# Will this change to a Trainium2 kernel pass its check?

The kernel runs 3 model parts in a row (loftr, citri, dsdec) on the 8 cores of one Trainium2 chip. It is written with Tile and Bass and kept as a source tree under src/, which a build step joins into one file. The check builds it, runs it in the instruction-level simulator with the race detector on, and compares the outputs with a reference. The source before the change passes.

## The change

~~~diff
--- a/src/citri/plan.py
+++ b/src/citri/plan.py
@@ -1,4 +1,4 @@
-WUP, WDOWN, WSQ, WEX = 12, 16, 23, 25
+WUP, WDOWN, WSQ, WEX = 12, 16, 21, 23
 DENSE = (
     "ones10 vc2 diag wdown vr3 vc3 csb cs turn ub mu2 c2 c2q rs3 pat qs qpad whose "
 )
--- a/src/common/rows.py
+++ b/src/common/rows.py
@@ -29,9 +29,10 @@
         sp.wait_ge(sem, value)
     sp.nop().then_inc(mark, 1)
 def store(k, every, out, send=None):
-    store = k.nc.sync.dma_start(out=out, in_=every, cond=k.pid == 0, max_dma_last_dim=512)
-    if send:
-        order = mybir.DependencyInfo(mybir.DependencyClass.Sync, mybir.DependencyReason.DATA)
-        k.tc.add_manual_dep(store.ins, send.ins.name, order, reason="behind the send")
+    for i in range(0, every.shape[0], 128):
+        store = k.nc.sync.dma_start(out=out[i:i + 128, :], in_=every[i:i + 128, :], cond=k.pid == 0, max_dma_last_dim=512)
+        if send and i == 0:
+            order = mybir.DependencyInfo(mybir.DependencyClass.Sync, mybir.DependencyReason.DATA)
+            k.tc.add_manual_dep(store.ins, send.ins.name, order, reason="behind the send")
     k.tc.no_sync_barrier()
 
--- a/src/dsdec/context.py
+++ b/src/dsdec/context.py
@@ -26,7 +26,7 @@
 def mix(k, n, mark):
     nc, a = k.nc, k.a
     for b in range(4):
-        stream.wait(nc.tensor, k, WUV[b])
+        stream.wait(nc.tensor, k, WUV + b)
     nc.tensor.wait_ge(k.act, n.act)
     nc.tensor.wait_ge(k.dve, n.dve)
     for h in range(16):
--- a/src/dsdec/load.py
+++ b/src/dsdec/load.py
@@ -3,8 +3,8 @@
     return k.a.lat[b][:], k.ins["dsdec_lat_past"][b].rearrange("(p j) c -> p j c", p=128), ()
 def columns_of(k, tile, name, *credits):
     return stream.pieces((tile[:, :, 0:352], k.ins["dsdec_w_" + name].rearrange("(b p) c -> p b c", p=128), credits))
-def values(k, b, *credits):
-    return k.a.wuv[b][:], k.ins["dsdec_w_uv"].rearrange("(b p) h e -> p b (h e)", p=128)[:, b], credits
+def values(k, b):
+    return k.a.wuv[b][:], k.ins["dsdec_w_uv"].rearrange("(b p) h e -> p b (h e)", p=128)[:, b], ()
 def keys(k):
     return k.a.wuk[:], k.ins["dsdec_w_uk"].rearrange("(b p) h e -> p b h e", p=128), ()
 def rotary(k):
@@ -14,10 +14,10 @@
 def latent(k):
     k.nc.sync.dma_start(out=k.a.wkv[:], in_=k.ins["dsdec_w_kv"].rearrange("(b p) c -> p b c", p=128)).then_inc(k.small.latent, 16)
 def third(k):
-    return [*(cache(k, b) for b in range(4, 6)), rotary(k), values(k, 2)]
+    return [rotary(k), *(cache(k, b) for b in range(4, 6)), values(k, 0)]
 def fourth(k):
     o = k.a.wo3[:], k.ins["dsdec_w_o"].rearrange("(b p) c -> p b c", p=128), ()
-    return [values(k, 3), o, *columns_of(k, k.a.wgate, "gate"), *down(k)]
+    return [*(values(k, b) for b in range(1, 4)), o, *columns_of(k, k.a.wgate, "gate")]
 def up(k, pe):
     return columns_of(k, k.a.wupg, "up", (k.pe, pe))
 def down(k):
--- a/src/dsdec/plan.py
+++ b/src/dsdec/plan.py
@@ -1,16 +1,16 @@
-LAT, WUK, WQ, ROT, WUV, WO, WGATE, WUP, WDOWN = (2, 7, 14, 15, 26, 27), 24, 17, 28, (21, 22, 29, 30), 31, 32, 39, 36
+LAT, WUK, WQ, ROT, WUV, WO, WGATE, WUP, WDOWN = (2, 7, 14, 15, 25, 26), 22, 17, 24, 27, 31, 32, 36, 40
 GATE = (
-    "ident eps e2r sq sqb vc2 gl wex wuk x3f x3 x3q r3 r3c ones10 wq3 wkv qn qr turn wukT rot rotT lat4 lat5 latT4 latT5 wuv2 wdown hid2 "
+    "ident eps e2r sq sqb vc2 gl wex wuk x3f x3 x3q r3 r3c ones10 wq3 wkv qn qr turn wukT rot rotT lat4 lat5 latT4 latT5 wuv0 wdown hid2 "
 )
 ATTEND = (
     "wdown hid2 precv gl y0o y1T ones5 ident eps qall qpad kvall latn lsq newg lrs vc3 krt turn latT0 latT1 latT2 latT3 latT4 latT5 rotT newT P smx sown snew dg PT whose pn PTn lat0 lat1 lat2 lat3 lat4 lat5 ctxT wuv0 wuv1 wuv2 "
-    "wuv3 wo3 wgate wupg wdown3 "
+    "wuv3 wo3 wgate wupg "
 )
 PROJECT = (
     "ones5 wo3 mixall "
 )
 MLP = (
-    "ones5 oall x3 xn xnq vc3 xg2 ones11 eps r4 wgate wupg gt ut tt "
+    "wdown3 ones5 oall x3 xn xnq vc3 xg2 ones11 eps r4 wgate wupg gt ut tt "
 )
 DOWN = (
     "ones5 hidall wdown3 "
--- a/src/loftr/plan.py
+++ b/src/loftr/plan.py
@@ -3,6 +3,6 @@
     "ident ones5 ones10 ones11 e0 eps edge x vr1 brow vc1 xh st1 mv1 rs1 hT neg ek kk vv qT sn sd wk wv wq vr2 vr2b vr1b "
 )
 DENSE = (
-    "ident eps e0 x edge vr1b vr2b gl lat0 lat1 lat2 lat3 latT0 latT1 latT2 wuv0 wuv1 wq3 sall sn sd qT neg mixT brow wo x1b ones5 mu1 c1 c1q rs2 h2 gb1 vc1 wmup hid1 wmdown y0c y0o "
+    "ident eps e0 x edge vr1b vr2b gl lat0 lat1 lat2 lat3 latT0 latT1 latT2 wq3 sall sn sd qT neg mixT brow wo x1b ones5 mu1 c1 c1q rs2 h2 gb1 vc1 wmup hid1 wmdown y0c y0o "
 )
 
--- a/src/schedule.py
+++ b/src/schedule.py
@@ -83,9 +83,9 @@
         n = cache.copied(k, n, 1, late[1], late[0], alone=True)
         vectors.vectors(k)
         n = vectors.turn(k, n)
-        n = d = mlp.down(k, n)
+        n = mlp.down(k, n)
         stream.run(k, plan2.WUP, [*load2.up(k), *(load3.cache(k, b) for b in range(2, 4))])
-        stream.run(k, plan2.WDOWN, [load2.down(k, o.pe), *load3.queries(k), *(load3.values(k, b, (k.pe, d.pe)) for b in range(2))])
+        stream.run(k, plan2.WDOWN, [load2.down(k, o.pe), *load3.queries(k)])
         down.bias(k)
         n, ready = conv.edges(k, n)
         n = load2.columns(k, vectors.columns(k, n, 2), 3)
@@ -140,7 +140,7 @@
     a = k.a
     with section(k, "gate", "0123456", plan3.GATE, ("kvs", 1, "kvs"), ("qs", 2, "qs")):
         stream.behind(k, 2)
-        stream.run(k, plan3.LAT[4], load3.third(k))
+        stream.run(k, plan3.ROT, load3.third(k))
         t = cache.turn_keys(k, n, 5)
         n = gate.excite(k, t, lambda n: cache.copy_keys(k, n, 5, t.pe))
         n = down.own(k, n, range(4))
@@ -158,10 +158,11 @@
     with section(k, "attend", "01234567", plan3.ATTEND, ("mixs", 1, "mixs"), ("begun1", 1, "y1r")):
         k.nc.gpsimd.nop().then_inc(k.mark.begun1, 1)
         stream.behind(k, 3)
-        stream.run(k, plan3.WUV[3], load3.fourth(k))
+        stream.run(k, plan3.WUV + 1, load3.fourth(k))
         t = latent.turn(k, n)
         n = p = scores.pack(k, t)
         n = vectors.pad(k, n, k.a.wgate)
+        consts.warm(k, 3, 10)
         n = y = down.parts(k, down.own(k, n, range(4, 6)), 0)
         n = down.gated(k, n, range(2), y.pe)
         n = g = latent.gains(k, n, t.pe)
@@ -182,13 +183,16 @@
         n = vectors.pad(k, n, k.a.wupg, y.pe)
         n = weights.maximum(k, n, 1, v.pe)
         n = b = weights.bias(k, n, 1)
+        consts.warm(k, 2, 8)
         n = f = weights.factors(k, n, 0, e.act)
         n = c = weights.turn(k, n, 0, f.dve)
         n = x = latent.back(k, n, key.dve)
+        consts.warm(k, 4, 10)
         n = y = down.gated(k, n, range(4, 8), y.pe)
         n = e = weights.powers(k, n, 1, b.dve)
         n = out2.turn(k, n, y.dve, k.mark.y1r)
         n = context.context(k, n, 0, (0, 1), ((k.act, c.act), (k.dve, x.dve)))
+        consts.warm(k, 4, 6)
         n = f = weights.factors(k, n, 1, e.act)
         n = c = weights.turn(k, n, 1, f.dve)
         n = context.context(k, n, 0, (2, 3), ())
@@ -220,15 +224,19 @@
             rows.send(k, (out2.places(k, k.y1), k.far.y1, k.sent.y1, ((k.mark.y1r, 1),)))
             k.nc.gpsimd.nop().then_inc(k.mark.rows1, 1)
         k.tc.no_sync_barrier()
+        with solo(k, "y0", k.y0[:, :], a.y0r[:]):
+            rows.landed(k, k.y0, k.far.y0, pieces[0], out.places(k, k.y0), k.own.y0, (k.mark.y0r, 1), k.mark.y0)
+        rows.store(k, k.y0[:, :], k.outs[0][:, :])
         send(0)
         with section(k, "project", "34", plan3.PROJECT, ("os", 1, "os")):
             n = oproj3.oproj(k, n, k.mark.os)
             consts.warm(k, 3, 32)
             close(k, n, "project")
-        with solo(k, "y0", k.y0[:, :], a.y0r[:]):
-            rows.landed(k, k.y0, k.far.y0, pieces[0], out.places(k, k.y0), k.own.y0, (k.mark.y0r, 1), k.mark.y0)
-        rows.store(k, k.y0[:, :], k.outs[0][:, :], send(1))
+        send(1)
+        stream.release(k)
         with section(k, "mlp", "2356", plan3.MLP, ("hid3", 1, "hid3")):
+            stream.behind(k, 4)
+            stream.run(k, plan3.WDOWN, load3.down(k))
             consts.warm(k, 6, 16)
             n = mlp3.norm(k, n)
             n = mlp3.gate(k, n, k.mark.hid3)
~~~

## Review

The change moves stream indices, splits rows.store into 128-row pieces and reorders the y0 landing before send. Which files of src are the likely places of the stream, section and placement code?

~~~text
$ wc -l src/*
    1 src/NAME
  206 src/build.py
    8 src/citri/config.py
   41 src/citri/conv.py
   69 src/citri/down.py
   62 src/citri/gate.py
   24 src/citri/load.py
   27 src/citri/norm.py
   11 src/citri/out.py
   13 src/citri/pair.py
    7 src/citri/plan.py
   29 src/citri/up.py
  104 src/common/arena.py
   48 src/common/consts.py
   17 src/common/cores.py
   25 src/common/exchange.py
    9 src/common/gemm.py
   26 src/common/kernel.py
   39 src/common/norms.py
   10 src/common/ops.py
   36 src/common/rows.py
   10 src/common/sections.py
   25 src/common/softmax.py
   25 src/common/stream.py
    5 src/common/transposes.py
   42 src/dsdec/cache.py
    3 src/dsdec/config.py
   37 src/dsdec/context.py
   16 src/dsdec/down.py
   15 src/dsdec/final.py
   38 src/dsdec/latent.py
   26 src/dsdec/load.py
   45 src/dsdec/mlp.py
   16 src/dsdec/oproj.py
   20 src/dsdec/plan.py
   57 src/dsdec/query.py
   37 src/dsdec/scores.py
   50 src/dsdec/vectors.py
   24 src/dsdec/weights.py
    6 src/loftr/config.py
   71 src/loftr/kv.py
   34 src/loftr/load.py
   62 src/loftr/mlp.py
   44 src/loftr/norm.py
   26 src/loftr/oproj.py
   19 src/loftr/out.py
    7 src/loftr/plan.py
   45 src/loftr/query.py
   22 src/loftr/state.py
    9 src/main.py
  251 src/schedule.py
 1899 total
~~~

The list shows src/common/stream.py, 25 lines, src/common/arena.py, 104 lines, and src/schedule.py, 251 lines, as the likely places. How do stream.run, stream.behind, stream.wait and stream.release number and wait for the loads?

~~~text
$ cat -n src/common/stream.py | sed -n '1,25p'
1	from src.common.kernel import RING
2	def run(k, first, loads):
3	    sp = k.nc.sync
4	    for i, (out, src, credits) in enumerate(loads, first):
5	        if i >= RING:
6	            sp.wait_ge(k.ring[i % RING], 16 * (i // RING))
7	        for sem, value in credits:
8	            sp.wait_ge(sem, value)
9	        sp.dma_start(out=out, in_=src).then_inc(k.ring[i % RING], 16)
10	PIECES = 4
11	def pieces(load):
12	    out, src, credits = load
13	    m = out.shape[1] // PIECES
14	    return [(out[:, i * m:i * m + m], src[:, i * m:i * m + m], () if i else credits) for i in range(PIECES)]
15	def landed(k, i):
16	    return k.ring[i % RING], 16 * (i // RING + 1)
17	def wait(engine, k, i, count=1):
18	    for j in range(count):
19	        engine.wait_ge(*landed(k, i + j))
20	def release(k):
21	    k.tc.no_sync_barrier()
22	    k.nc.gpsimd.nop().then_inc(k.go, 1)
23	    k.tc.no_sync_barrier()
24	def behind(k, i):
25	    k.nc.sync.wait_ge(k.go, i)
~~~

stream.py showed that load i waits for 16*(i//RING) on ring i%RING, a wait demands 16 more, and release increments k.go by one. What order do lines 76 to 155 of schedule.py give the streams?

~~~text
$ cat -n src/schedule.py | sed -n '76,155p'
76	        n = mlp.bias(k, n)
77	        late = []
78	        def more(n, act):
79	            late.extend((n.pe, ((7, 0, (k.act, act), (k.act, n.act - 1)),)))
80	            return cache.turned(k, n, 1, late[1])
81	        n = mlp.norm(k, n, *between(k, 0, (3, 4, (k.act, 0), (k.act, 0))), more)
82	        n = mlp.up(k, n)
83	        n = cache.copied(k, n, 1, late[1], late[0], alone=True)
84	        vectors.vectors(k)
85	        n = vectors.turn(k, n)
86	        n = d = mlp.down(k, n)
87	        stream.run(k, plan2.WUP, [*load2.up(k), *(load3.cache(k, b) for b in range(2, 4))])
88	        stream.run(k, plan2.WDOWN, [load2.down(k, o.pe), *load3.queries(k), *(load3.values(k, b, (k.pe, d.pe)) for b in range(2))])
89	        down.bias(k)
90	        n, ready = conv.edges(k, n)
91	        n = load2.columns(k, vectors.columns(k, n, 2), 3)
92	        n = conv.run(k, n, ready)
93	        c = n.pe
94	        n = norm2.bias(k, vectors.blank(k, n))
95	        k.nc.gpsimd.nop().then_inc(k.mark.begun, 1)
96	        pe, one, two = [], ((6, 4, (k.act, 0), (k.act, n.act + 6)),), []
97	        def fill(i, n):
98	            pe.append(n.pe)
99	            if i == 0:
100	                return out.copy(k, out.turn(k, n), n.pe + 2, (0,))
101	            if i == 1:
102	                return cache.turned(k, n, 2, one)
103	            if i == 2:
104	                n = cache.copied(k, n, 2, one, pe[1], alone=True, halves=(0,))
105	                two.append((7, 6, (k.act, 0), (k.dve, n.dve)))
106	                return n
107	            k.nc.scalar.wait_ge(k.act, n.act)
108	            k.nc.scalar.nop().then_inc(k.mark.norm3, 1)
109	            k.nc.scalar.preload_act_table_set("gelu_apprx_tanh_and_others")
110	            return out.copy(k, cache.turned(k, n, 3, two), pe[0] + 2, (1, 2))
111	        n = norm2.run(k, n, c, fill)
112	        k.nc.vector.wait_ge(k.dve, n.dve)
113	        k.nc.vector.nop().then_inc(k.mark.h3, 1)
114	        h3 = n.dve
115	        n = cache.copied(k, n, 2, one, pe[1], alone=True, halves=(1,))
116	        k.nc.scalar.wait_ge(k.act, n.act)
117	        k.nc.scalar.nop().then_inc(k.mark.y0r, 1)
118	        close(k, n, "dense")
119	    k.tc.no_sync_barrier()
120	    return n, h3, pe[3], two
121	def half(k, n, dve, pe, two):
122	    with section(k, "pair", "012367", plan2.PAIR, ("gate", 3, "e2s psend", "45")):
123	        n = up.run(k, n, True, dve)
124	        n = vectors.gains(k, n, k.a.wq3, 0, 384, *(stream.landed(k, plan3.WQ + i) for i in range(stream.PIECES)))
125	        before = n.act
126	        stream.behind(k, 1)
127	        stream.run(k, plan2.WSQ, [load2.squeeze(k), load3.keys(k), load2.excite(k)])
128	        load3.latent(k)
129	        n = up.run(k, n, False, free=[before - 3 + b for b in range(4)], between=down.rows(k, n, before))
130	        n = cache.copied(k, n._replace(pe=n.pe + 1), 3, two, pe)
131	        n = gate.sums(k, n, k.mark.gate)
132	        m, act = n, n.act
133	        n = down.partial(k, n, range(1), act)
134	        n = gate.squeeze(k, n, k.mark.gate)
135	        n = vectors.gains(k, n, k.a.wkv, 0, 72, (k.small.latent, 16))
136	        n = down.partial(k, n, range(1, 8), act)
137	        close(k, n, "pair")
138	    return n
139	def third(k, n):
140	    a = k.a
141	    with section(k, "gate", "0123456", plan3.GATE, ("kvs", 1, "kvs"), ("qs", 2, "qs")):
142	        stream.behind(k, 2)
143	        stream.run(k, plan3.LAT[4], load3.third(k))
144	        t = cache.turn_keys(k, n, 5)
145	        n = gate.excite(k, t, lambda n: cache.copy_keys(k, n, 5, t.pe))
146	        n = down.own(k, n, range(4))
147	        n = gate.forward(k, n)
148	        n = q = query3.project(k, n)
149	        n = query3.absorb(k, n, q, k.mark.qs, k.mark.kvs)
150	        n = r = cache.rotary(k, n, 0, 2)
151	        n = cache.rotary(k, n, 1, 0, (k.act, q.act))
152	        n = cache.latents(k, n, 4, (5, 1, (k.mark.qs, 2), (k.mark.qs, 2)))
153	        n = cache.latents(k, n, 5, (3, 2, (k.mark.kvs, 1), (k.dve, r.dve)))
154	        n = cache.rotary(k, n, 2, 4)
155	        close(k, n, "gate")
~~~

Lines 76 to 155 showed streams at plan2.WUP, WDOWN, WSQ and plan3.LAT[4], with k.go waits 1 and 2. The releases were not shown there. Which releases, stream starts and stores stand in lines 156 to 232?

~~~text
$ cat -n src/schedule.py | sed -n '156,232p'
156	    return n
157	def fourth(k, n):
158	    with section(k, "attend", "01234567", plan3.ATTEND, ("mixs", 1, "mixs"), ("begun1", 1, "y1r")):
159	        k.nc.gpsimd.nop().then_inc(k.mark.begun1, 1)
160	        stream.behind(k, 3)
161	        stream.run(k, plan3.WUV[3], load3.fourth(k))
162	        t = latent.turn(k, n)
163	        n = p = scores.pack(k, t)
164	        n = vectors.pad(k, n, k.a.wgate)
165	        n = y = down.parts(k, down.own(k, n, range(4, 6)), 0)
166	        n = down.gated(k, n, range(2), y.pe)
167	        n = g = latent.gains(k, n, t.pe)
168	        n = down.gated(k, n, range(2, 4), y.pe)
169	        k.nc.tensor.wait_ge(k.act, p.act)
170	        k.nc.tensor.wait_ge(k.dve, p.dve)
171	        n = scores.past(k, n, 0, range(2))
172	        n = key = latent.sums(k, n, g)
173	        n = u = scores.past(k, n, 0, range(2, 5))
174	        n = weights.maximum(k, n, 0, u.pe)
175	        n = scores.new(k, n, key.dve)
176	        n = b = weights.bias(k, n, 0)
177	        n = e = weights.powers(k, n, 0, b.dve)
178	        n = v = scores.past(k, n, 1, range(5))
179	        n = down.own(k, n, range(6, 8))
180	        n = y = down.parts(k, n, 1)
181	        stream.run(k, plan3.WUP, load3.up(k, y.pe))
182	        n = vectors.pad(k, n, k.a.wupg, y.pe)
183	        n = weights.maximum(k, n, 1, v.pe)
184	        n = b = weights.bias(k, n, 1)
185	        n = f = weights.factors(k, n, 0, e.act)
186	        n = c = weights.turn(k, n, 0, f.dve)
187	        n = x = latent.back(k, n, key.dve)
188	        n = y = down.gated(k, n, range(4, 8), y.pe)
189	        n = e = weights.powers(k, n, 1, b.dve)
190	        n = out2.turn(k, n, y.dve, k.mark.y1r)
191	        n = context.context(k, n, 0, (0, 1), ((k.act, c.act), (k.dve, x.dve)))
192	        n = f = weights.factors(k, n, 1, e.act)
193	        n = c = weights.turn(k, n, 1, f.dve)
194	        n = context.context(k, n, 0, (2, 3), ())
195	        n = context.context(k, n, 1, range(4), ((k.dve, c.dve),))
196	        n = context.copies(k, n, n.pe)
197	        n = context.mix(k, n, k.mark.mixs)
198	        consts.warm(k, 3, 24)
199	        close(k, n, "attend")
200	    return n
201	def run(k):
202	    a = k.a
203	    pieces = [len(rows.sends(places[0])) for places in (out.places(k, k.y0), out2.places(k, k.y1))]
204	    n = first(k)
205	    state.gather(k)
206	    n, *two = second(k, n)
207	    pair.norm(k, lambda arm: rows.arm_sends(k, arm, out.places(k, k.y0), k.far.y0, k.sent.y0, ((k.mark.y0r, 1),)), k.y0[:, :], a.y0r[:])
208	    stream.release(k)
209	    with exchange.together(k.tc, gate.gather(k), *query3.scatter(k)) as send:
210	        n = half(k, n, *two)
211	        send(0)
212	        stream.release(k)
213	        pair.parts(k, n)
214	        n = third(k, n)
215	        send(1, 2)
216	    stream.release(k)
217	    with exchange.together(k.tc, oproj3.gather_mix(k), oproj3.gather_o(k), mlp3.gather_hidden(k), down3.gather(k)) as send:
218	        n = fourth(k, n)
219	        with solo(k, "rows1", k.y1[:, :], a.y1r[:]):
220	            rows.send(k, (out2.places(k, k.y1), k.far.y1, k.sent.y1, ((k.mark.y1r, 1),)))
221	            k.nc.gpsimd.nop().then_inc(k.mark.rows1, 1)
222	        k.tc.no_sync_barrier()
223	        send(0)
224	        with section(k, "project", "34", plan3.PROJECT, ("os", 1, "os")):
225	            n = oproj3.oproj(k, n, k.mark.os)
226	            consts.warm(k, 3, 32)
227	            close(k, n, "project")
228	        with solo(k, "y0", k.y0[:, :], a.y0r[:]):
229	            rows.landed(k, k.y0, k.far.y0, pieces[0], out.places(k, k.y0), k.own.y0, (k.mark.y0r, 1), k.mark.y0)
230	        rows.store(k, k.y0[:, :], k.outs[0][:, :], send(1))
231	        with section(k, "mlp", "2356", plan3.MLP, ("hid3", 1, "hid3")):
232	            consts.warm(k, 6, 16)
~~~

Releases stand at schedule.py lines 208, 212 and 216, so the added behind(k, 4) meets the added release after send(1). How are tiles placed in arena.py?

~~~text
$ cat -n src/common/arena.py | sed -n '1,80p'
1	from src.common.ops import BF, F32
2	BASE, END = 16640, 229344
3	BANKS = 8
4	def lay(base, *items):
5	    out = {}
6	    for name, shape, dtype in items:
7	        size = 4 if dtype == F32 else 2
8	        for n in shape[1:]:
9	            size *= n
10	        out[name] = (base, shape, dtype)
11	        base += -(-size // 32) * 32
12	    return out, base
13	CONST = [
14	    ("ident", [128, 128], BF), ("ones5", [128, 128], BF), ("ones10", [128, 128], BF), ("ones11", [128, 128], BF),
15	    ("e0", [128, 184], BF), ("edge", [128, 4], F32), ("eps", [128, 4], F32), ("brow", [128, 4, 512], BF),
16	    ("vr1", [8, 128], BF), ("vr1b", [20, 128], BF), ("vc1", [128, 28], F32), ("vr2", [88, 128], BF), ("vr2b", [57, 128], BF), ("vc2", [128, 145], F32),
17	    ("vr3", [36, 128], BF), ("vc3", [128, 36], F32), ("turn", [64, 64], BF),
18	    ("whose", [96, 2, 6], BF), ("cs", [64, 2], F32), ("csb", [64, 2], BF),
19	]
20	ACT1 = [
21	    ("x", [128, 2, 512], BF), ("xh", [128, 2, 512], BF), ("st1", [128, 2, 6], F32), ("mv1", [128, 2, 2], F32), ("rs1", [128, 2], F32),
22	    ("hT", [128, 4, 192], BF), ("neg", [128, 2, 512], F32), ("ek", [128, 2, 512], BF), ("kk", [128, 2, 512], BF), ("vv", [128, 2, 4, 129], BF),
23	    ("ssend", [128, 4, 65], BF), ("sall", [128, 8, 260], BF), ("sn", [128, 4, 128], BF), ("sd", [128, 4, 128], BF),
24	    ("qT", [128, 4, 184], BF), ("mixT", [128, 4, 184], BF), ("x1b", [128, 4, 184], BF), ("c1", [128, 4, 184], BF), ("c1q", [128, 4, 184], BF),
25	    ("mu1", [128, 184], F32), ("rs2", [128, 184], F32), ("h2", [128, 4, 185], BF), ("gb1", [128, 8], F32), ("hid1", [128, 8, 184], BF),
26	]
27	KEEP = [("y0c", [128, 4, 184], BF), ("y0o", [128, 4, 128], BF), ("y0r", [128, 2, 512], BF)]
28	ACT2 = [
29	    ("ub", [128, 8, 128], BF), ("c2", [128, 8, 128], BF), ("c2q", [128, 8, 128], BF), ("mu2", [128, 128], F32), ("rs3", [128, 128], F32),
30	    ("h3", [128, 8, 129], BF), ("gb2", [128, 8], F32), ("h3p", [128, 8, 129], BF),
31	    ("hid2", [128, 8, 2, 132], BF), ("pat", [128, 14], BF), ("precv", [128, 8, 128], BF), ("ysb", [128, 8], BF),
32	    ("e2s", [128, 121], BF), ("e2r", [128, 8, 121], BF), ("sq", [128, 4], F32), ("sqb", [128, 1], BF), ("gl", [128, 3, 8], F32),
33	    ("y1T", [128, 8, 128], BF), ("y1r", [128, 1024], BF),
34	]
35	ACT3 = [
36	    ("x3f", [128, 8, 48], F32), ("x3", [128, 8, 48], BF), ("x3q", [128, 8, 48], BF), ("r3", [128, 48], F32), ("r3c", [48, 1], F32),
37	    ("qn", [128, 2, 48], BF), ("qr", [64, 2, 48], BF), ("qs", [128, 8, 10, 6], BF), ("qall", [128, 8, 10, 6], BF), ("qpad", [128, 5, 6, 32], BF),
38	    ("kvs", [48, 72], BF), ("kvall", [6, 8, 72], BF), ("latn", [6, 512], BF), ("lsq", [128, 24], BF), ("newg", [128, 4, 6], F32), ("lrs", [128, 6], F32), ("krt", [64, 6], BF),
39	    ("newT", [128, 5, 6], BF), ("P", [96, 2, 512], BF), ("smx", [96, 2, 6], F32), ("sown", [96, 2, 3], F32), ("snew", [96, 2], F32), ("dg", [96, 2, 96], BF), ("PT", [128, 2, 4, 96], BF), ("pn", [96, 2, 6], BF), ("PTn", [6, 2, 96], BF), ("ctxT", [128, 4, 96], BF),
40	    ("y2T", [128, 16, 48], BF), *((f"y2r{q}", [48, 512], BF) for q in range(4)), ("rotT", [64, 6, 512], BF),
41	]
42	PSEND = [("psend", [128, 8, 128], BF)]
43	ACT3B = [
44	    ("mixs", [128, 16, 6], BF), ("mixall", [128, 8, 96], BF), ("os", [128, 2, 48], BF), ("oall", [128, 8, 96], BF),
45	    ("xn", [128, 16, 48], F32), ("xnq", [128, 16, 48], BF), ("xg2", [128, 16, 48], BF), ("r4", [128, 48], F32),
46	    ("gt", [128, 3, 48], F32), ("tt", [128, 3, 48], F32), ("ut", [128, 3, 48], F32), ("hid3", [128, 3, 48], BF), ("fs", [128, 96], BF),
47	]
48	W1 = [("wk", [128, 4, 512], BF), ("wv", [128, 4, 512], BF), ("wq", [128, 4, 512], BF), ("wo", [128, 4, 512], BF)]
49	W1B = [("wdown", [128, 8, 1024], BF)]
50	W1C = [("wupg", [128, 16, 384], BF)]
51	W2 = [("wmup", [128, 4, 1024], BF), ("wmdown", [128, 8, 512], BF)]
52	W2B = [(f"wuv{b}", [128, 2048], BF) for b in range(4)]
53	W3 = [("wup", [128, 8, 1024], BF)]
54	W3B = [("wgate", [128, 16, 384], BF), ("hidall", [128, 8, 144], BF), ("fall", [128, 8, 96], BF)]
55	W4 = [(f"latT{b}", [128, 4, 512], BF) for b in range(3)]
56	DIAG = [("diag", [128, 8, 11, 128], BF)]
57	DIAGB = [*((f"latT{b}", [128, 4, 512], BF) for b in range(3, 6)), ("wo3", [128, 16, 256], BF)]
58	LATE = [("wdown3", [128, 24, 256], BF)]
59	OWN = [("wq3", [128, 16, 384], BF), ("wsq", [128, 8, 128], BF), ("wex", [128, 1024], BF), *((f"lat{b}", [128, 4, 512], BF) for b in range(6)),
60	       ("rot", [128, 6, 4, 64], BF),
61	       ("wkv", [128, 16, 72], BF), ("wuk", [128, 4, 2, 128], BF), ("wukT", [128, 2, 512], BF)]
62	def plan():
63	    spots, marks = {}, {}
64	    def put(mark, base, items, room=None):
65	        got, end = lay(base, *items)
66	        assert room is None or end <= base + room, (mark, end - base, room)
67	        spots.update(got)
68	        marks[mark] = end
69	        return end
70	    a = put("const", BASE, CONST)
71	    b = max(put("act1", a, ACT1), put("act3", a, ACT3))
72	    c = put("keep", b, KEEP)
73	    d = put("act2", c, ACT2)
74	    put("psend", spots["c2"][0], PSEND, 2048)
75	    put("act3b", c, ACT3B, 12832)
76	    e = put("w1", d, W1)
77	    put("w1b", d, W1B, e - d)
78	    put("w1c", d, W1C, e - d)
79	    f = put("w2", e, W2)
80	    put("w2b", e, W2B, f - e)
~~~

arena.py lays wuv over the wmup and wmdown area. The stream order in dsdec/load.py and its lists is only partly visible in the change. What do third, fourth, up, down, queries and keys return, line by line?

~~~text
$ cat -n src/dsdec/load.py | sed -n '1,26p'
1	from src.common import stream
2	def cache(k, b):
3	    return k.a.lat[b][:], k.ins["dsdec_lat_past"][b].rearrange("(p j) c -> p j c", p=128), ()
4	def columns_of(k, tile, name, *credits):
5	    return stream.pieces((tile[:, :, 0:352], k.ins["dsdec_w_" + name].rearrange("(b p) c -> p b c", p=128), credits))
6	def values(k, b, *credits):
7	    return k.a.wuv[b][:], k.ins["dsdec_w_uv"].rearrange("(b p) h e -> p b (h e)", p=128)[:, b], credits
8	def keys(k):
9	    return k.a.wuk[:], k.ins["dsdec_w_uk"].rearrange("(b p) h e -> p b h e", p=128), ()
10	def rotary(k):
11	    return k.a.rot[:], k.ins["dsdec_rot_past"].rearrange("b (p j) c -> p b j c", p=128), ()
12	def queries(k):
13	    return stream.pieces((k.a.wq3[:], k.ins["dsdec_w_q"].rearrange("(b p) c -> p b c", p=128), ()))
14	def latent(k):
15	    k.nc.sync.dma_start(out=k.a.wkv[:], in_=k.ins["dsdec_w_kv"].rearrange("(b p) c -> p b c", p=128)).then_inc(k.small.latent, 16)
16	def third(k):
17	    return [*(cache(k, b) for b in range(4, 6)), rotary(k), values(k, 2)]
18	def fourth(k):
19	    o = k.a.wo3[:], k.ins["dsdec_w_o"].rearrange("(b p) c -> p b c", p=128), ()
20	    return [values(k, 3), o, *columns_of(k, k.a.wgate, "gate"), *down(k)]
21	def up(k, pe):
22	    return columns_of(k, k.a.wupg, "up", (k.pe, pe))
23	def down(k):
24	    w = k.ins["dsdec_w_down"].rearrange("(r i) c -> i r c", r=8)
25	    t = k.a.wdown3[:].rearrange("p (r o) c -> p r o c", o=3)
26	    return [*((t[:, :, o, :], w[128 * o:128 * o + 128], ()) for o in range(2)), (t[0:96, :, 2, :], w[256:352], ())]
~~~

load.py showed 3 wdown3 loads. WUV is used in context.py line 29 as a tuple, which the change turns into WUV + b. The numbering closes. The PSUM banks of the added warm matmuls are still open. What bank does consts.warm write, and with what wait or count?

~~~text
$ cat -n src/common/consts.py | sed -n '1,48p'
1	import math
2	import concourse.bass as bass
3	import numpy as np
4	from src.common import transposes
5	from src.common.ops import AF, OP
6	from src.loftr.config import EPS, EPS_MIX, NP, ROWS, SMALL
7	def fixed(k, n):
8	    nc, a = k.nc, k.a
9	    for t, v in ((a.ones5[:], 1 / 512), (a.brow[:], 0.0), (a.e0[:], 0.0)):
10	        nc.vector.memset(t, v).then_inc(k.dve, 1)
11	    nc.vector.wait_ge(k.dve, n.dve + 3)
12	    for t, v in ((a.e0[0:1, :], 1.0), *((a.eps[:, i:i + 1], v) for i, v in enumerate((EPS, EPS_MIX, EPS_MIX * SMALL, math.log(SMALL))))):
13	        nc.vector.memset(t, v).then_inc(k.dve, 1)
14	    nc.gpsimd.memset(a.ident[:], 0.0).then_inc(k.pool, 1)
15	    nc.gpsimd.wait_ge(k.pool, n.pool + 1)
16	    nc.gpsimd.affine_select(out=a.ident[:], in_=a.ident[:], compare_op=OP.not_equal, fill=1.0, base=0, pattern=[[-1, 128]], channel_multiplier=1).then_inc(k.pool, 1)
17	    nc.gpsimd.memset(a.hT[:, :, NP:], 0.0).then_inc(k.pool, 1)
18	    return n._replace(dve=n.dve + 8, pool=n.pool + 3)
19	def means(k, n):
20	    for t, v in ((k.a.ones10[:], 1 / 1024), (k.a.ones11[:], 1 / 2048)):
21	        k.nc.vector.memset(t, v).then_inc(k.dve, 1)
22	    return n._replace(dve=n.dve + 2)
23	def warm(k, bank, count):
24	    for i in range(count):
25	        k.nc.tensor.matmul(k.a.f32(bank)[:, 0:128], k.a.ones5[:], k.a.ones5[:], start=True, stop=True)
26	def edges(k, engine, pid):
27	    table = np.ones((8, 128, 4), np.float32)
28	    own = np.zeros(256, np.float32)
29	    for first, count, before, after in ROWS:
30	        own[first + before:first + count - after] = 1
31	    table[:, :, 0] = own[:128]
32	    table[:, :64, 1] = table[:, 64:, 1] = own[128:192]
33	    table[0, :, 2] = 0
34	    table[7, :, 3] = 0
35	    masks = k.nc.inline_tensor(table, name="masks")
36	    engine.dma_start(out=k.a.edge[:], in_=masks[bass.ds(pid, 1), :, :].rearrange("o p f -> (o p) f")).then_inc(k.small.edge, 16)
37	def rows(engine, sem, tile, vectors):
38	    at = 0
39	    for v in vectors:
40	        flat = v.rearrange("(r c) -> r c", c=128) if len(v.shape) == 1 else v.rearrange("j (b c) -> (j b) c", c=128)
41	        engine.dma_start(out=tile[at:at + flat.shape[0], :], in_=flat).then_inc(sem, 16)
42	        at += flat.shape[0]
43	def turn(k, n, rows, count, bank, out):
44	    nc, a = k.nc, k.a
45	    transposes.turn(k, bank, ((rows[0:count, :], 0),)).then_inc(k.pe, 1)
46	    nc.scalar.wait_ge(k.pe, n.pe + 1)
47	    nc.scalar.activation(out=out, in_=a.bf(bank)[:, 0:count], func=AF.Copy).then_inc(k.act, 1)
48	    return n._replace(pe=n.pe + 1, act=n.act + 1)
~~~

warm writes columns 0 to 127 of the given bank with no wait and no increment. The four added warms in attend hit banks 3, 2, 4 and 4. Which banks do latent.turn, sums and back use, and who reads them?

~~~text
$ cat -n src/dsdec/latent.py | sed -n '1,38p'
1	from src.common.gemm import product
2	from src.common.ops import AF, OP, spread
3	from src.common import transposes
4	from src.dsdec.config import VEC
5	def turn(k, n):
6	    kv = k.a.kvall[:].rearrange("b r c -> b (r c)")
7	    transposes.turn(k, 0, ((kv[:, c * 128:min(c * 128 + 128, 576)], c * 6) for c in range(5))).then_inc(k.pe, 1)
8	    return n._replace(pe=n.pe + 1)
9	def gains(k, n, pe):
10	    nc, a = k.nc, k.a
11	    nc.scalar.wait_ge(k.pe, pe)
12	    nc.scalar.activation(out=a.lsq[:], in_=a.bf(0)[:, 0:24], func=AF.Square).then_inc(k.act, 1)
13	    nc.vector.wait_ge(k.act, n.act + 1)
14	    lat = a.bf(0)[:, 0:24].rearrange("p (c b) -> p c b", c=4)
15	    nc.vector.tensor_tensor(a.newg[:], lat, spread(a.vc3[:, VEC["g_c"]:VEC["g_c"] + 4], 2, 6), OP.mult).then_inc(k.dve, 1)
16	    nc.vector.tensor_copy(a.krt[:], a.bf(0)[0:64, 24:30]).then_inc(k.dve, 1)
17	    return n._replace(act=n.act + 1, dve=n.dve + 2)
18	def sums(k, n, g):
19	    nc, a = k.nc, k.a
20	    nc.tensor.wait_ge(k.act, g.act)
21	    product(k, a.f32(1)[:, 0:6], ((a.ones5[:], a.lsq[:, c * 6:c * 6 + 6]) for c in range(4))).then_inc(k.pe, 1)
22	    nc.tensor.wait_ge(k.dve, g.dve)
23	    nc.tensor.matmul(a.f32(2)[0:64, 0:6], a.turn[:], a.krt[:], start=True, stop=True).then_inc(k.pe, 1)
24	    nc.scalar.wait_ge(k.pe, n.pe + 1)
25	    nc.scalar.activation(out=a.lrs[:], in_=a.f32(1)[:, 0:6], func=AF.Ln, bias=a.eps[:, 1:2]).then_inc(k.act, 1)
26	    nc.scalar.wait_ge(k.act, n.act + 1)
27	    nc.scalar.activation(out=a.lrs[:], in_=a.lrs[:], func=AF.Exp, scale=-0.5).then_inc(k.act, 1)
28	    nc.vector.wait_ge(k.pe, n.pe + 2)
29	    nc.vector.tensor_copy(a.newT[0:64, 4, :], a.f32(2)[0:64, 0:6]).then_inc(k.dve, 1)
30	    nc.vector.wait_ge(k.act, n.act + 2)
31	    nc.vector.tensor_tensor(a.newT[:, 0:4, :], a.newg[:], spread(a.lrs[:], 1, 4), OP.mult).then_inc(k.dve, 1)
32	    return n._replace(pe=n.pe + 2, act=n.act + 2, dve=n.dve + 2)
33	def back(k, n, dve):
34	    k.nc.tensor.wait_ge(k.dve, dve)
35	    transposes.turn(k, 3, ((k.a.newT[:, c, :], c * 128) for c in range(4))).then_inc(k.pe, 1)
36	    k.nc.vector.wait_ge(k.pe, n.pe + 1)
37	    k.nc.vector.tensor_copy(k.a.latn[:], k.a.bf(3)[0:6, 0:512]).then_inc(k.dve, 1)
38	    return n._replace(pe=n.pe + 1, dve=n.dve + 1)
~~~

latent.turn writes bank 0, sums writes banks 1 and 2 with vector reading bank 2, back writes bank 3 with vector reading it. Which banks do scores.pack, past and new write, and who reads them?

~~~text
$ cat -n src/dsdec/scores.py | sed -n '1,37p'
1	from src.common.gemm import product
2	from src.common.ops import AX, OP
3	BANKS, NEW = (4, 7), 3
4	def pack(k, n):
5	    for h, (copy, sem) in enumerate(((k.nc.vector.tensor_copy, k.dve), (k.nc.scalar.copy, k.act))):
6	        src = k.a.qall[:].rearrange("p r (c h) b -> p h c b r", h=2)[:, h]
7	        copy(k.a.qpad[:].rearrange("p c b (r h) -> p h c b r", h=2)[:, h, :, :, 0:8], src).then_inc(sem, 1)
8	    return n._replace(act=n.act + 1, dve=n.dve + 1)
9	def span(k, t):
10	    return k.a.f32(BANKS[t])[0:96, :]
11	def new_span(k, t):
12	    return k.a.snew[:, t:t + 1]
13	def past(k, n, t, parts):
14	    nc, a = k.nc, k.a
15	    for c in parts:
16	        for i in range(3):
17	            b, p = 3 * t + i, 128 if c < 4 else 64
18	            keys = a.latT[b][:, c, :] if c < 4 else a.rotT[:, b, :]
19	            ins = nc.tensor.matmul(span(k, t)[32 * i:32 * i + 32], a.qpad[0:p, c, b, :], keys, start=c == 0, stop=c == 4)
20	    if parts[-1] == 4:
21	        ins.then_inc(k.pe, 1)
22	        n = n._replace(pe=n.pe + 1)
23	    return n
24	def new(k, n, keys):
25	    nc, a = k.nc, k.a
26	    nc.tensor.wait_ge(k.dve, keys)
27	    for t in range(2):
28	        s = slice(3 * t, 3 * t + 3)
29	        pieces = [(a.qpad[0:p, c, s, :].rearrange("p b r -> p (b r)"), a.newT[0:p, c, s]) for c, p in enumerate((128, 128, 128, 128, 64))]
30	        ins = product(k, a.f32(NEW)[0:96, s], pieces)
31	    ins.then_inc(k.pe, 1)
32	    nc.vector.wait_ge(k.pe, n.pe + 1)
33	    own = a.whose[:, 0, 0:3].unsqueeze(1).broadcast_to([96, 2, 3])
34	    nc.vector.tensor_tensor(a.sown[:], a.f32(NEW)[0:96, 0:6].rearrange("p (t i) -> p t i", t=2), own, OP.mult).then_inc(k.dve, 1)
35	    nc.vector.wait_ge(k.dve, n.dve + 1)
36	    nc.vector.tensor_reduce(a.snew[:], a.sown[:], AX.X, OP.add).then_inc(k.dve, 1)
37	    return n._replace(pe=n.pe + 1, dve=n.dve + 2)
~~~

scores span for t=0 is bank 4 and for t=1 bank 7; scores.new uses bank 3 with vector reading it. What reads bank 4 in weights, and what does the tensor engine wait on?

~~~text
$ cat -n src/dsdec/weights.py | sed -n '1,24p'
1	from src.common import softmax
2	from src.dsdec.config import SCALE
3	from src.dsdec.scores import span
4	def maximum(k, n, t, pe):
5	    return softmax.maximum(k, n, span(k, t), k.a.smx[:, t, :], pe)
6	def bias(k, n, t):
7	    return softmax.bias(k, n, k.a.snew[:, t:t + 1], k.a.smx[:, t, :], SCALE)
8	def powers(k, n, t, dve):
9	    return softmax.powers(k, n, span(k, t), k.a.P[:, t, :], k.a.snew[:, t:t + 1], k.a.smx[:, t, :], SCALE, dve)
10	def factors(k, n, t, act):
11	    a = k.a
12	    return softmax.factors(k, n, a.smx[:, t, :], act, (a.dg[:, t, :], a.ident[0:96, 0:96]), (a.pn[:, t, :], a.whose[:, t, :]))
13	def turn(k, n, t, dve):
14	    nc, a = k.nc, k.a
15	    bank = a.f32(2 + t)
16	    nc.tensor.wait_ge(k.dve, dve)
17	    for j in range(4):
18	        nc.tensor.matmul(bank[:, j * 96:j * 96 + 96], a.P[:, t, j * 128:j * 128 + 128], a.dg[:, t, :], start=True, stop=True)
19	    nc.tensor.matmul(bank[0:6, 384:480], a.pn[:, t, :], a.ident[0:96, 0:96], start=True, stop=True).then_inc(k.pe, 1)
20	    engine, copy, sem = ((nc.scalar, nc.scalar.copy, k.act), (nc.vector, nc.vector.tensor_copy, k.dve))[t]
21	    engine.wait_ge(k.pe, n.pe + 1)
22	    copy(a.PT[:, t].rearrange("p j c -> p (j c)"), bank[:, 0:384]).then_inc(sem, 1)
23	    copy(a.PTn[:, t, :], bank[0:6, 384:480]).then_inc(sem, 1)
24	    return n._replace(pe=n.pe + 1, **({"dve": n.dve + 2} if t else {"act": n.act + 2}))
~~~

powers reads bank 4 through the span, turn writes bank 2 for t=0 and bank 3 for t=1, and the tensor engine waits on f.dve. Which engine reads in softmax.powers, and does factors carry that act count into its dve count?

~~~text
$ cat -n src/common/softmax.py | sed -n '1,25p'
1	from src.common.ops import AF, AX, OP
2	def maximum(k, n, src, stats, pe):
3	    k.nc.vector.wait_ge(k.pe, pe)
4	    k.nc.vector.reduce_max(stats[:, 0:1], src, AX.X).then_inc(k.dve, 1)
5	    return n._replace(dve=n.dve + 1)
6	def bias(k, n, apart, stats, scale):
7	    k.nc.vector.wait_ge(k.dve, n.dve)
8	    k.nc.vector.tensor_scalar(stats[:, 1:2], stats[:, 0:1], apart, -scale, OP.max, OP.mult).then_inc(k.dve, 1)
9	    return n._replace(dve=n.dve + 1)
10	def powers(k, n, src, out, apart, stats, scale, dve):
11	    act = k.nc.scalar
12	    act.wait_ge(k.dve, dve)
13	    act.activation(out=out, in_=src, func=AF.Exp, scale=scale, bias=stats[:, 1:2], accum_out=stats[:, 2:3]).then_inc(k.act, 1)
14	    act.activation(out=stats[:, 3:4], in_=apart, func=AF.Exp, scale=scale, bias=stats[:, 1:2]).then_inc(k.act, 1)
15	    return n._replace(act=n.act + 2)
16	def factors(k, n, stats, act, diagonal, own):
17	    v = k.nc.vector
18	    v.wait_ge(k.act, act)
19	    v.tensor_tensor(stats[:, 4:5], stats[:, 2:3], stats[:, 3:4], OP.add).then_inc(k.dve, 1)
20	    v.wait_ge(k.dve, n.dve + 1)
21	    v.reciprocal(stats[:, 5:6], stats[:, 4:5]).then_inc(k.dve, 1)
22	    v.wait_ge(k.dve, n.dve + 2)
23	    v.tensor_scalar(diagonal[0], diagonal[1], stats[:, 5:6], None, OP.mult).then_inc(k.dve, 1)
24	    v.tensor_scalar(own[0], own[1], stats[:, 5:6], stats[:, 3:4], OP.mult, OP.mult).then_inc(k.dve, 1)
25	    return n._replace(dve=n.dve + 4)
~~~

factors on vector waits for powers' act count, and turn 0 makes the tensor engine wait on f.dve, so bank 4 scores are read before the later warms. Which banks do context.context, copies and mix use?

~~~text
$ cat -n src/dsdec/context.py | sed -n '1,37p'
1	from src.common import stream
2	from src.common.gemm import product
3	from src.dsdec.plan import WUV
4	def context(k, n, t, blocks, ready):
5	    nc, a = k.nc, k.a
6	    for sem, value in ready:
7	        nc.tensor.wait_ge(sem, value)
8	    for c in blocks:
9	        cols, at = slice(c * 128, c * 128 + 128), (c % 2) * 96 + t * 48
10	        bank = a.f32(c // 2)
11	        for i in range(3):
12	            for j in range(4):
13	                nc.tensor.matmul(bank[:, at + 16 * i:at + 16 * i + 16], a.lat[3 * t + i][:, j, cols], a.PT[:, t, j, 32 * i:32 * i + 16],
14	                                 start=t == 0 and c % 2 == 0 and i == 0 and j == 0, stop=False, skip_group_check=True)
15	        rows = a.PTn[:, t, :].rearrange("b (i h) -> b i h", i=3)[:, :, 0:16]
16	        ins = nc.tensor.matmul(bank[:, at:at + 48], a.latn[:, cols], rows, start=False, stop=True, skip_group_check=True)
17	        if t and c % 2:
18	            ins.then_inc(k.pe, 1)
19	            n = n._replace(pe=n.pe + 1)
20	    return n
21	def copies(k, n, pe):
22	    for h, (engine, copy, sem) in enumerate(((k.nc.scalar, k.nc.scalar.copy, k.act), (k.nc.vector, k.nc.vector.tensor_copy, k.dve))):
23	        engine.wait_ge(k.pe, pe - 1 + h)
24	        copy(k.a.ctxT[:, 2 * h:2 * h + 2, :].rearrange("p c n -> p (c n)"), k.a.f32(h)[:, 0:192]).then_inc(sem, 1)
25	    return n._replace(act=n.act + 1, dve=n.dve + 1)
26	def mix(k, n, mark):
27	    nc, a = k.nc, k.a
28	    for b in range(4):
29	        stream.wait(nc.tensor, k, WUV[b])
30	    nc.tensor.wait_ge(k.act, n.act)
31	    nc.tensor.wait_ge(k.dve, n.dve)
32	    for h in range(16):
33	        ins = product(k, a.f32(2)[:, h * 6:h * 6 + 6], ((a.wuv[c][:, h * 128:h * 128 + 128], a.ctxT[:, c, h:96:16]) for c in range(4)))
34	    ins.then_inc(k.pe, 1)
35	    nc.vector.wait_ge(k.pe, n.pe + 1)
36	    nc.vector.tensor_copy(a.mixs[:].rearrange("p h b -> p (h b)"), a.f32(2)[:, 0:96]).then_inc(mark, 1)
37	    return n._replace(pe=n.pe + 1)
~~~

context uses banks 0 and 1, so the bank 4 warms meet no reader there; mix's WUV + b is 27 to 30. What result does the check give for the changed kernel?

## Verdict

1. The change renumbers loads, moves wuv0 and wuv1 out of dense and wdown3 into mlp, adds four warms and splits stores.
2. Numbers: WSQ 21, WUK 22, WEX 23, ROT 24, LAT 25 and 26, WUV 27 to 30, WO 31, WGATE 32 to 35, WUP 36 to 39, WDOWN 40 to 42 match the lists. stream.py lines 5 to 6 order ring reuse.
3. wuv0 and wuv1 lie over wmup (arena.py 79 to 80). The credit d.pe ordered them before; now GATE and ATTEND use them after dense closes.
4. Fourth release (after 208, 212, 216) precedes mlp behind a barrier, so behind(4) is met.
5. Warms, the heaviest risk: bank 3 precedes scores.new; bank 2 follows scores.new's wait on key.dve, which covers latent.py 29; bank 4 follows weights.turn's wait on f.dve, which covers powers. context uses 0 and 1.
6. Stores: how a condition is lowered per DMA was not shown, a small open risk.
7. Likely passes.

Forecast: passes.

## The check

~~~text
tile_stack_loftr_citri_dsdec.py: 49 modules, 1752 lines
Relative error of output 0 in the simulator: 2.839e-03
Relative error of output 1 in the simulator: 3.354e-03
Relative error of output 2 in the simulator: 4.728e-03
1 passed
~~~

## What the pass rests on

The run printed 1 passed with errors of at most 4.728e-03, so the changed kernel passes; why it passes is not printed. The next question is whether the tensor engine's wait in context.mix for loads WUV + b is what orders its reads of wuv.

After the change wuv0 is loaded in the gate section and wuv1 to wuv3 at the start of attend, with no credits. context.mix, lines 28 to 29, makes the tensor engine wait for ring counts of loads 27 to 30 before its products read wuv. The attend section's mixs value comes from the vector engine's copy in context.mix and its begun1 value from a gpsimd nop, not from these DMAs. Without the waits, the tensor engine's reads should be unordered with the DMA writes, and the race detector should report a data race.

~~~diff
--- a/src/dsdec/context.py
+++ b/src/dsdec/context.py
@@ -25,8 +25,6 @@
     return n._replace(act=n.act + 1, dve=n.dve + 1)
 def mix(k, n, mark):
     nc, a = k.nc, k.a
-    for b in range(4):
-        stream.wait(nc.tensor, k, WUV + b)
     nc.tensor.wait_ge(k.act, n.act)
     nc.tensor.wait_ge(k.dve, n.dve)
     for h in range(16):
~~~

The build should succeed. The run likely ends with a RaceCondition between the DMA write of a wuv tile and the tensor engine's matmul read in context.mix; the values themselves would likely have landed by then.

~~~text
tile_stack_loftr_citri_dsdec.py: 49 modules, 1750 lines
E   concourse.bass_interp.WorkerRaceCondition: Worker process crashed during simulation: 1 (exit code 1), 2 (exit code 1), 3 (exit code 1), 4 (exit code 1), 5 (exit code 1), 6 (exit code 1), 7 (exit code 1), 8 (exit code 1)
E   Worker 1 raised bass_rust.RaceCondition: Single-core race (core 0)
E   READ(timed_kernel/wuv0_215) without proper synchronization with prior op WRITE(timed_kernel/wuv0_215) that updates ring3 to 64, but this READ only waited on ring3 >= 48. The prior op is SDMA packets on HWDGE queue of SP (qSPDynamicHW) engines 0,1,2,3,4,5,6,7,8,9,10,11,12,13,14,15 (#54 on engine 0).
E   Prior Instruction I-4344 :  SP DMACopy wait:S[fin_dense]>=4 out=[dt.bfloat16@timed_kernel/wuv0_215_set:[[2048, 128], [1, 2048]]] in=[dt.bfloat16@dsdec_w_uv_set:[[2048, 128], [1, 2048]]] queue=qSPDynamicHW mode=Copy oob_is_err=True cce_op=AluOpType.bypass single_packet=False ant_dge_precooked=True  update:S[ring3]+=16 layer=timed_kernel
E   Current Instruction I-4985 :  PE Matmult wait:S[at_dve]>=181 out=[dt.float32@bank2_set:[[512, 128], [1, 6]]] in=[dt.bfloat16@timed_kernel/ctxT_164_set:[[384, 128], [16, 6]], dt.bfloat16@timed_kernel/wuv0_215_set:[[2048, 128], [1, 128]]] start_tensor_calc=True stop_tensor_calc=False tile_size=(128, 128) tile_position=(0, 0)  layer=timed_kernel
E   Prior WRITE AP: PhysicalAccessPattern(ap=[[2048, 128], [1, 2048]], offset=0, dtype=dt.bfloat16, dynamic_ap_info=None, memref='timed_kernel/wuv0_215', memsetref='timed_kernel/wuv0_215_set', shape_register=None, bass_ap=None)
E   Current READ AP: PhysicalAccessPattern(ap=[[2048, 128], [1, 128]], offset=0, dtype=dt.bfloat16, dynamic_ap_info=None, memref='timed_kernel/wuv0_215', memsetref='timed_kernel/wuv0_215_set', shape_register=None, bass_ap=None)
E   Shadow view of prior WRITE:1274
E   Shadow view of current READ:459
E   Prior Instruction Traceback:
E     File "test_sim_stack_loftr_citri_dsdec.py", line 1161, in test_tile_stack_loftr_citri_dsdec
E       _rtest()
E     File "test_sim_stack_loftr_citri_dsdec.py", line 867, in test_tile_stack_loftr_citri_dsdec
E       _ret = tile_stack_loftr_citri_dsdec_kernel(tc, ins, outs)
E     File "src/main.py:9, in tile_stack_loftr_citri_dsdec_kernel
E       schedule__run(common_kernel__Kernel(tc, ins, outs))
E     File "src/schedule.py:218, in schedule__run
E       n = schedule__third(k, n)
E     File "src/schedule.py:143, in schedule__third
E       common_stream__run(k, dsdec_plan__ROT, dsdec_load__third(k))
E     File "src/common/stream.py:9, in common_stream__run
E       sp.dma_start(out=out, in_=src).then_inc(k.ring[i % common_kernel__RING], 16)
E   Current Instruction Traceback:
E     File "test_sim_stack_loftr_citri_dsdec.py", line 1161, in test_tile_stack_loftr_citri_dsdec
E       _rtest()
E     File "test_sim_stack_loftr_citri_dsdec.py", line 867, in test_tile_stack_loftr_citri_dsdec
E       _ret = tile_stack_loftr_citri_dsdec_kernel(tc, ins, outs)
E     File "src/main.py:9, in tile_stack_loftr_citri_dsdec_kernel
E       schedule__run(common_kernel__Kernel(tc, ins, outs))
E     File "src/schedule.py:222, in schedule__run
E       n = schedule__fourth(k, n)
E     File "src/schedule.py:201, in schedule__fourth
E       n = dsdec_context__mix(k, n, k.mark.mixs)
E     File "src/dsdec/context.py:31, in dsdec_context__mix
E       ins = common_gemm__product(k, a.f32(2)[:, h * 6:h * 6 + 6], ((a.wuv[c][:, h * 128:h * 128 + 128], a.ctxT[:, c, h:96:16]) for c in range(4)))
E     File "src/common/gemm.py:6, in common_gemm__product
E       ins = k.nc.tensor.matmul(out, w, x, start=start and i == 0, stop=stop and i == len(pieces) - 1, skip_group_check=shared)
E   caused by RuntimeError: in instruction I-4985: OpDebugInfo(OpDebugInfoData { op_name: None, tensorizer_id: None, filename: Some("tile_stack_loftr_citri_dsdec.py"), lineno: Some(172), bass_funcname: Some("common_gemm__product"), kernel_name: Some("test_tile_stack_loftr_citri_dsdec:timed_kernel"), 
E   (The other workers' errors are in this exception's `raised`, and on stderr.)
1 failed
~~~

## Why

In the changed kernel, the gate section runs load3.third from plan3.ROT, so wuv0 is load 27; attend runs load3.fourth from plan3.WUV + 1, so wuv1 to wuv3 are loads 28 to 30. context.mix makes the tensor engine wait for these four loads through WUV + b before its matmuls, and the check passed. With those waits deleted, the run failed with RaceCondition: a matmul read of wuv0 had waited only for ring3 >= 48, while the DMA that wrote wuv0 raises ring3 to 64. The two runs do not isolate the other renumbered loads, the added warms, the store pieces, the fourth release, the dropped d.pe credit or the moved wdown3 load. In these runs, mix held with waits on the ring counts of its wuv loads, and failed with a race on wuv0 without them.

Read before the verdict: src/common/stream.py:1-25, src/schedule.py:76-155, src/schedule.py:156-232, src/common/arena.py:1-80, src/dsdec/load.py:1-26, src/common/consts.py:1-48, src/dsdec/latent.py:1-38, src/dsdec/scores.py:1-37, src/dsdec/weights.py:1-24, src/common/softmax.py:1-25, src/dsdec/context.py:1-37.
